# Will this change to a Trainium2 kernel pass its check?

The kernel runs 3 model parts in a row (vith, stable3, phimoe) on the 8 cores of one Trainium2 chip. It is written with Tile and Bass and kept as a source tree under src/, which a build step joins into one file. The check builds it, runs it in the instruction-level simulator with the race detector on, and compares the outputs with a reference. The source before the change passes.

## The change

~~~diff
--- a/src/common/sections.py
+++ b/src/common/sections.py
@@ -11,10 +11,10 @@
     ).split(),
     "second": (
         "eye low lowT sel eps st mv rcp y0 row3 rows4 w3 hn w_o3 cs sn P3a0 P3a1 P3b0 P3b1 part3 y1 qkT3 qk3 v3 mix3 inbox3 "
-        "mT3 rot turn h hall res slot places backs "
+        "mT3 rot turn h hall res "
     ).split(),
     "third": (
-        "eye sel colf y0 slot pick w_gate0 w_gate1 w_gate1b w_upm inbox3 w_dn_b w_dn_a0 w_dn_a1 hall y1b hid_rows sg hid4 hxT yx backs "
+        "eye sel colf y0 slot places pick w_gate0 w_gate1 w_gate1b w_upm inbox3 w_dn_b w_dn_a0 w_dn_a1 hall y1b hid_rows sg hid4 hxT yx backs "
         "res inbox4 y2 "
     ).split(),
 }
--- a/src/phimoe/finish.py
+++ b/src/phimoe/finish.py
@@ -10,13 +10,13 @@
     k.pool.wait_ge(k.s.d_free, after_d)
     src = k.t.yx[:, h * 1024 : h * 1024 + 1024]
     push(k, k.t.inbox4[:, h], src, (k.s.r_m, k.s.r_m2)[h], k.s.t_m, rearrange="R p (S n) -> S p R n", sizes={"S": 8})
-def combine(k, h, i, d):
+def combine(k, h, i, d, after_d):
     s, T, pe, dve = k.s, k.t, k.pe, k.dve
     out = k.pd[d % 2][:, 0, :128]
     if i == 0:
         pe.wait_ge((s.r_m, s.r_m2)[h], GAIN)
         dve.wait_ge(s.r_res, 2 * GAIN)
-    pe.wait_ge(s.d_free, max(d - 1, 0))
+    pe.wait_ge(s.d_free, max(d - 1, after_d))
     for r in range(8):
         op = pe.matmul(out, T.backs[:, r, i * 128 : i * 128 + 128], T.inbox4[:, h, r], start=r == 0, stop=r == 7)
     op.then_inc(s.d_full, 1)
--- a/src/phimoe/order.py
+++ b/src/phimoe/order.py
@@ -1,5 +1,5 @@
 from src.common import warm
-from src.phimoe import experts, finish, load
+from src.phimoe import experts, finish, load, route
 from src.stable3 import finish as stable3_finish
 def first_pass(k, a, d, y1b):
     load.late(k)
@@ -11,16 +11,18 @@
     stable3_finish.send_tile(k, 0, y1b, a)
     d = experts.units(k, d)
     a, d = experts.down(k, a, d, lambda *x: finish.send_experts(k, *x))
+    d = route.backs(k, d)
     a = stable3_finish.fold_tile(k, 1, a)
     stable3_finish.send_tile(k, 1, y1b, a)
     return a, d
 def some(k):
     return k.t.w_upm[:, 0].rearrange("p b n -> p (b n)")[:, :512]
 def output(k, a, d, y2):
-    warm.keep_d(k, d, some(k), 8)
+    ready = d
+    warm.keep_d(k, d, some(k), 6)
     for h in range(2):
         for i in range(2):
-            d = finish.combine(k, h, i, d)
+            d = finish.combine(k, h, i, d, ready)
         finish.send_output(k, h, d, y2)
     return a, d
 
--- a/src/stable3/order.py
+++ b/src/stable3/order.py
@@ -4,7 +4,6 @@
 from src.phimoe import finish as phimoe_finish
 from src.phimoe import load as phimoe_load
 from src.phimoe import norm as phimoe_norm
-from src.phimoe import route
 from src.stable3 import attend, finish, out_proj, qkv
 from src.vith import finish as vith_finish
 from src.vith import order as vith_order
@@ -26,6 +25,8 @@
     u = t + 1
     def also(place, a, d):
         return extra[place](a, d) if place in extra else (a, d)
+    def idle(d):
+        warm.keep_d(k, d, k.t.w3[:, 9].rearrange("p s c -> p (s c)")[:, :512], 1)
     a = rows = qkv.project(k, "qk", t, a)
     qkv.rotate(k, t, rows)
     d = qkv.project(k, "v", t, d, by=k.dve)
@@ -46,11 +47,14 @@
         phimoe_norm.give_credit(k, a)
         k.w3_read = a
     a, d = also("v_u", a, d)
+    idle(d)
     a = weighed = weights(k, t, a, lifted)
+    idle(d)
     a = cols = qkv.columns(k, u, a)
     a, d = also("weights", a, d)
     d = mixed = attend.values(k, t, d, weighed)
     a, d = also("values", a, d)
+    idle(d)
     d = attend.row_max(k, u, 0, d, cols)
     a = flipped = out_proj.flip_mix(k, t, a, mixed)
     d = scored = attend.row_max(k, u, 1, d, cols)
@@ -66,6 +70,7 @@
     a, d = chunk(k, t, 3, a, d, flipped, 0)
     a = flipped = out_proj.flip_mix(k, u, a, mixed)
     a, d = also("last", a, d)
+    idle(d)
     for c in range(4):
         a, d = chunk(k, u, c, a, d, flipped, c % 2)
         if t == 0 and c == 0:
@@ -105,11 +110,9 @@
     def rows_out(a, d):
         finish.send_rows(k, y1)
         return a, d
-    def backs(a, d):
-        return a, route.backs(k, d)
     def norm(a, d):
         phimoe_norm.root(k, 9, rows[0])
         phimoe_norm.send(k, 9)
         return a, d
-    return pair(k, 2, a, d, v=fold_low, qk=fold_high, v_u=rows_out, weights=norm, last=backs)
+    return pair(k, 2, a, d, v=fold_low, qk=fold_high, v_u=rows_out, weights=norm)
 
~~~

## Review

The diff drops slot, places and backs from the list "second" of sections.py, adds places to "third", where slot and backs already stand, and moves route.backs into first_pass. Which lines of src/ name backs, places, slot and pick, and so which code reads or writes them?

~~~text
$ grep -rnE '\b(backs|places|slot|pick)\b' src
src/stable3/order.py:108:    def backs(a, d):
src/stable3/order.py:109:        return a, route.backs(k, d)
src/stable3/order.py:114:    return pair(k, 2, a, d, v=fold_low, qk=fold_high, v_u=rows_out, weights=norm, last=backs)
src/stable3/finish.py:7:    slot = ring[n % 2]
src/stable3/finish.py:11:    sums(k, slot, T.inbox3, 1280 * h, 320, last=False)
src/stable3/finish.py:13:        op = pe.matmul(slot[chunk(c), 0, :320], T.eye[:96, rows], T.y0[:, 320 * c : 320 * c + 320], start=False, stop=True)
src/stable3/finish.py:18:        op = copy(T.y1[rows, lo : lo + 320], slot[chunk(c), 0, :320])
src/stable3/finish.py:22:    s, T, pe, act, slot = k.s, k.t, k.pe, k.act, k.pa[a % 2]
src/stable3/finish.py:27:            out, lo = slot[chunk(c), h, :320], 320 * c
src/stable3/finish.py:32:    act.copy(T.y1b[:, i], slot[:, :, :320]).then_inc(s.a_free, 1)
src/stable3/weights.py:23:    s, T, pe, act, slot = k.s, k.t, k.pe, k.act, k.pa[a % 2]
src/stable3/weights.py:31:            op = pe.matmul(slot[rows, b, :480], T.bcol[:, n, :], T.raw3[:, :, n // 10, n % 10, b * 160 : b * 160 + 160], start=n < 4, stop=n >= 16)
src/stable3/weights.py:34:    act.copy(T.row3[:], slot[:, :, :480]).then_inc(s.a_free, 1)
src/stable3/qkv.py:29:    slot, parts = ring[n % 2], {"qk": (0, 1), "v": (2,)}[part]
src/stable3/qkv.py:37:            pe.matmul(slot[:, u, :320], tokens, T.w3[:, j, x], start=j == 0, stop=False)
src/stable3/qkv.py:41:        op = pe.matmul(slot[:, u, :320], T.rows4[:], T.row3[:, :, x * 160 : x * 160 + 160], start=False, stop=True)
src/stable3/qkv.py:45:    heads = slot[:, : len(parts), :320].rearrange("p s (h e) -> p s h e", e=80)
src/common/flip.py:2:def blocks(slot, n, width):
src/common/flip.py:3:    return slot[:, 0, : n * width // 2].bitcast(BF).rearrange("p (n w) -> p n w", n=n)
src/common/sections.py:5:        "bcol rows4 angles raw3 w3 tmp3 alln hn w_o3 gates gates_f chosen chosen_b count route pick pick_g place_b slot places gates_all "
src/common/sections.py:14:        "mT3 rot turn h hall res slot places backs "
src/common/sections.py:17:        "eye sel colf y0 slot pick w_gate0 w_gate1 w_gate1b w_upm inbox3 w_dn_b w_dn_a0 w_dn_a1 hall y1b hid_rows sg hid4 hxT yx backs "
src/common/fold.py:4:def sums(k, slot, inbox, lo, width, last=True, sel=None):
src/common/fold.py:9:            op = k.pe.matmul(slot[chunk(c), 0, :width], sel[:, i, :], inbox[:, i, cols], start=i == 0, stop=i == 1 and last)
src/common/fold.py:12:    s, pe, dve, slot = k.s, k.pe, k.dve, k.pd[d % 2]
src/common/fold.py:15:    sums(k, slot, inbox, lo, width, sel=sel).then_inc(s.d_full, 1)
src/common/fold.py:18:        op = dve.tensor_tensor(out(c), slot[chunk(c), 0, :width], add(c), OP.add)
src/vith/norm2.py:52:    for lo, banks, width, move, eng, free, full, n, slot in (
src/vith/norm2.py:59:                op = pe.matmul(slot[:, b, x * 128 : x * 128 + 128], T.h2r[:, i, lo + b * width + x :: 10], T.eye[:], start=True, stop=True)
src/vith/norm2.py:62:        moved = slot[:, :banks, : width * 128].rearrange("p b (x n) -> p b x n", n=128)
src/vith/order.py:12:    slot, free = arena.deep(k, a + 1)
src/vith/order.py:15:        k.pe.matmul(slot[:, 0, :], k.t.eye[:], k.t.xs[:, 0, :512], start=True, stop=True)
src/vith/order.py:192:            d = route.places(k, d)
src/vith/embed.py:23:    slot, free = deep(k, a)
src/vith/embed.py:26:        op = flip(k, blocks(slot[:, u : u + 1], 5, 128), normed(k, t), ROWS, range(5 * u, 5 * u + 5), 10)
src/vith/embed.py:30:        op = act.copy(k.t.hT[:, 5 * u : 5 * u + 5, t * 128 : t * 128 + 128], blocks(slot[:, u : u + 1], 5, 128))
src/vith/qkv.py:7:    slot, free = ring(k, a)
src/vith/qkv.py:8:    out = slot[:, 0, : 160 * len(part)]
src/vith/qkv.py:24:    slot, free = deep(k, a)
src/vith/qkv.py:25:    out = blocks(slot, 4, 128)
(98 lines in all)
~~~

The grep showed route.places called at src/vith/order.py:192 and the old route.backs call at src/stable3/order.py:109, but the 98 hits were cut before src/phimoe, so backs writers stayed hidden. The diff calls route.backs in a new place; which tiles, counters and engines does src/phimoe/route.py use for places and backs?

~~~text
$ cat -n src/phimoe/route.py | sed -n '25,95p'
25	    pe.matmul(ps[:, 8:72], T.one_all[:], T.upper[:, :64], start=True, stop=True)
26	    pe.matmul(ps[:, 96:112], T.upper[:], T.chosen_all[:, 0], start=True, stop=True)
27	    pe.matmul(ps[:, 112:128], T.upper[:], T.chosen_all[:, 1], start=True, stop=False)
28	    pe.matmul(ps[:, 112:128], T.one_all[:], T.chosen_all[:, 0], start=False, stop=True)
29	    for x in range(2):
30	        op = pe.matmul(ps[64 * x : 64 * x + 64, 128:129], T.upper[:, :SLOTS], T.one_all[:, :1], start=True, stop=True)
31	    op.then_inc(s.d_full, 1)
32	    dve.wait_ge(s.d_full, d + 1)
33	    dve.tensor_scalar(T.slot[:, :1], ps[:, 128:129], 1.0, None, OP.add)
34	    dve.scalar_tensor_tensor(T.place_b[:], ps[:, 96:128].rearrange("p (i x) -> p i x", i=2), 1.0, T.chosen_all[:], OP.add, OP.mult)
35	    dve.tensor_copy(T.route[:, :4], ps[:, :4])
36	    dve.tensor_reduce(T.count[:], ps[:, 72:88], AX.X, OP.max).then_inc(s.gate, 1)
37	    dve.tensor_copy(T.route[:, 8:], ps[:, 8:72]).then_inc(s.d_free, 1)
38	    dve.wait_ge(s.d_free, d + 1)
39	    seat(k).then_inc(s.gate, 1)
40	    return d + 1
41	def seat(k):
42	    T, dve = k.t, k.dve
43	    row = T.route[:, 8:]
44	    for i in range(2):
45	        for x in range(2):
46	            c = slice(2 * i + x, 2 * i + x + 1)
47	            cols = slice(x * SLOTS, x * SLOTS + SLOTS)
48	            dve.tensor_scalar(T.pick[:, i, cols], row, T.route[:, c], T.chosen[:, c], OP.is_equal, OP.mult)
49	            op = dve.tensor_scalar(T.pick_g[:, i, cols], row, T.route[:, c], T.gates_f[:, c], OP.is_equal, OP.mult)
50	    return op
51	def flip_places(k, d):
52	    s, T, pe, dve = k.s, k.t, k.pe, k.dve
53	    out, gates = flipped(k.pd[d % 2])[:16].rearrange("p (i t) -> p i t", i=2), k.pd[d % 2][:, 1, :1]
54	    pe.wait_ge(s.gate, 4)
55	    pe.wait_ge(s.d_free, max(d - 1, 0))
56	    for i in range(2):
57	        pe.transpose(out[:, i, :], T.place_b[:, i, :], T.eye[:])
58	    for i in range(2):
59	        op = pe.matmul(gates, T.pick_g[:, i, :], T.one_all[:, :1], start=i == 0, stop=i == 1)
60	    op.then_inc(s.d_full, 1)
61	    dve.wait_ge(s.d_full, d + 1)
62	    dve.tensor_copy(T.slot[:, 1:], gates)
63	    dve.tensor_copy(T.places[:], out).then_inc(s.d_free, 1)
64	    return d + 1
65	def backs(k, d):
66	    s, T, pe, dve = k.s, k.t, k.pe, k.dve
67	    for r in range(0, 8, 4):
68	        slot = k.pd[d % 2]
69	        pe.wait_ge(s.d_free, max(d - 1, 0))
70	        for u in range(4):
71	            for x in range(2):
72	                expert = 2 * (r + u) + x
73	                rows = T.eye[:16, expert : expert + 1].to_broadcast([16, SLOTS])
74	                out = slot[64 * x : 64 * x + 64, u // 2, u % 2 * 256 : u % 2 * 256 + 256]
75	                op = pe.matmul(out, rows, T.places[:].rearrange("p i t -> p (i t)"), start=True, stop=True)
76	        op.then_inc(s.d_full, 1)
77	        dve.wait_ge(s.d_full, d + 1)
78	        found = T.backs[:, r : r + 4].rearrange("p (b u) t -> p b (u t)", b=2)
79	        dve.tensor_scalar(found, slot[:], T.slot[:, :1], None, OP.is_equal).then_inc(s.d_free, 1)
80	        d += 1
81	    return d
82	def flipped(slot, n=256):
83	    return slot[:, 0, : n // 2].bitcast(BF)
84	def flip_back(k, slot):
85	    out = flipped(slot).rearrange("p (i t) -> p i t", i=2)
86	    for i in range(2):
87	        op = k.pe.transpose(out[:, i, :], k.t.pick_g[:, i, :], k.t.eye[:])
88	    return op
~~~

route.py:65-81 showed that backs reads places, slot and eye and writes backs by the DVE, with the PE filling pd, raising d by 2. Hazards: places or slot overlaid or moved before the later read; backs overlaid on live bytes; pd order and counts. From the hunk in sections.py, what are the lists, and how are names carried between sections?

~~~text
$ cat -n src/common/sections.py | sed -n '1,80p'
1	TILES = {
2	    "vith": (
3	        "eye low lowT one_row sel sel2 cols colf eps st mv rcp upper one_all zero b_qkv row_qkv bcol_a hT xn xn2 w_raw w_qkv xs qk v "
4	        "qkT P w_o w_up w_down own b_o b_down xo got mix mT h2 h2T x1 all2 h2r hid0 hid1 part0 part1 part2 inbox y0 n1 nT row3 "
5	        "bcol rows4 angles raw3 w3 tmp3 alln hn w_o3 gates gates_f chosen chosen_b count route pick pick_g place_b slot places gates_all "
6	        "chosen_all w_gate0 w_gate1 w_gate1b w_upm cs sn qk3 v3 mix3 "
7	    ).split(),
8	    "first": (
9	        "eye low lowT sel eps st mv rcp x1 inbox y0 n1 nT row3 rows4 w3 alln hn w_o3 w_upm cs sn P3a0 P3a1 P3b0 P3b1 part3 "
10	        "qkT3 qk3 v3 mix3 inbox3 mT3 rot turn w_dn_a0 w_dn_b "
11	    ).split(),
12	    "second": (
13	        "eye low lowT sel eps st mv rcp y0 row3 rows4 w3 hn w_o3 cs sn P3a0 P3a1 P3b0 P3b1 part3 y1 qkT3 qk3 v3 mix3 inbox3 "
14	        "mT3 rot turn h hall res slot places backs "
15	    ).split(),
16	    "third": (
17	        "eye sel colf y0 slot pick w_gate0 w_gate1 w_gate1b w_upm inbox3 w_dn_b w_dn_a0 w_dn_a1 hall y1b hid_rows sg hid4 hxT yx backs "
18	        "res inbox4 y2 "
19	    ).split(),
20	}
21	def tiles(k, name):
22	    return [getattr(k.t, n)[:] for n in TILES[name]] + [p[:] for p in k.pa + k.pd]
23	def marked(k, name, mark):
24	    k.pe.sem_inc(mark, 1)
25	    return {(mark, 1): tiles(k, name)}
26	def finished(k, name, a, d):
27	    return {use: tiles(k, name) for use in ((k.s.a_full, a), (k.s.a_free, a), (k.s.d_full, d), (k.s.d_free, d))}
~~~

sections.py:22-27 turns each list into tile views and maps uses of semaphores to them; it does not show who reads the map or where the memory lies. Which lines of src/ call tiles, marked or finished, place these tiles at offsets, or call backs, combine, first_pass and keep_d?

~~~text
$ grep -rnE '"(backs|places|slot|eye|inbox4|y2|w3|hall|hid_rows|yx|hxT|w_dn_a0)|\b(backs|places|slot|hid4|yx) ?=|sections|sections\.|finished\(|marked\(|tiles\(|keep_d\(|first_pass|combine\(|T\.places|t\.places|\.backs' src
src/stable3/order.py:109:        return a, route.backs(k, d)
src/stable3/plan.py:9:    "w3": (31744, (128, 10, 3, 320), BF, 2, 7),
src/stable3/finish.py:7:    slot = ring[n % 2]
src/stable3/finish.py:22:    s, T, pe, act, slot = k.s, k.t, k.pe, k.act, k.pa[a % 2]
src/stable3/weights.py:4:def combine(k, j):
src/stable3/weights.py:23:    s, T, pe, act, slot = k.s, k.t, k.pe, k.act, k.pa[a % 2]
src/schedule.py:2:from src.common.sections import finished, marked
src/schedule.py:25:    y2 = [nc.dram_tensor(f"y2_{h}", [256, 1024], BF) for h in range(2)]
src/schedule.py:32:        done |= marked(k, "vith", s.mark_v)
src/schedule.py:37:        done |= marked(k, "first", s.mark_f)
src/schedule.py:43:        done |= marked(k, "second", s.mark_s)
src/schedule.py:49:        a, d = phimoe.first_pass(k, a, d, y1[1:])
src/schedule.py:52:        done |= finished(k, "third", a, d)
src/common/warm.py:6:def keep_d(k, d, data, count):
src/common/sections.py:3:        "eye low lowT one_row sel sel2 cols colf eps st mv rcp upper one_all zero b_qkv row_qkv bcol_a hT xn xn2 w_raw w_qkv xs qk v "
src/common/sections.py:9:        "eye low lowT sel eps st mv rcp x1 inbox y0 n1 nT row3 rows4 w3 alln hn w_o3 w_upm cs sn P3a0 P3a1 P3b0 P3b1 part3 "
src/common/sections.py:13:        "eye low lowT sel eps st mv rcp y0 row3 rows4 w3 hn w_o3 cs sn P3a0 P3a1 P3b0 P3b1 part3 y1 qkT3 qk3 v3 mix3 inbox3 "
src/common/sections.py:17:        "eye sel colf y0 slot pick w_gate0 w_gate1 w_gate1b w_upm inbox3 w_dn_b w_dn_a0 w_dn_a1 hall y1b hid_rows sg hid4 hxT yx backs "
src/common/sections.py:21:def tiles(k, name):
src/common/sections.py:23:def marked(k, name, mark):
src/common/sections.py:25:    return {(mark, 1): tiles(k, name)}
src/common/sections.py:26:def finished(k, name, a, d):
src/common/sections.py:27:    return {use: tiles(k, name) for use in ((k.s.a_full, a), (k.s.a_free, a), (k.s.d_full, d), (k.s.d_free, d))}
src/common/consts.py:4:    "eye": (0, (128, 128), BF, 0, 8),
src/common/fold.py:12:    s, pe, dve, slot = k.s, k.pe, k.dve, k.pd[d % 2]
src/vith/order.py:105:            warm.keep_d(k, d, k.t.qkT[:, 0, :512], 2)
src/vith/order.py:120:    warm.keep_d(k, d, k.t.qkT[:, 0, :512], 5)
src/vith/order.py:126:        weights.combine(k, j)
src/vith/order.py:129:    warm.keep_d(k, d, k.t.qkT[:, 0, :512], 2)
src/vith/order.py:144:    warm.keep_d(k, d, some, 8)
src/vith/order.py:162:                weights.combine(k, 2 + f // 2)
src/vith/order.py:170:            weights.combine(k, j)
src/vith/order.py:174:            weights.combine(k, 8 + f // 2)
src/phimoe/experts.py:67:        eng, free, full, n, slot = ring(k, q, a, d)
src/phimoe/experts.py:78:    s, T, pe, act, slot = k.s, k.t, k.pe, k.act, k.pa[a % 2]
src/phimoe/experts.py:106:        eng, free, full, n, slot = ring(k, c + 1, a, d)
src/phimoe/route.py:63:    dve.tensor_copy(T.places[:], out).then_inc(s.d_free, 1)
src/phimoe/route.py:68:        slot = k.pd[d % 2]
src/phimoe/route.py:75:                op = pe.matmul(out, rows, T.places[:].rearrange("p i t -> p (i t)"), start=True, stop=True)
src/phimoe/route.py:78:        found = T.backs[:, r : r + 4].rearrange("p (b u) t -> p b (u t)", b=2)
(57 lines in all)
~~~

The grep showed the layout tuples such as src/stable3/plan.py:9 with an offset and two numbers after the dtype, and schedule.py:32-52 as the users of marked and finished; combine in finish.py fell past the cut. How do the sections follow each other in src/schedule.py, beginning from those calls?

~~~text
$ cat -n src/schedule.py | sed -n '1,65p'
1	from src.common.exchange import SENT, TO_FIRST
2	from src.common.sections import finished, marked
3	from src.common.types import BF
4	from src.phimoe import further
5	from src.phimoe import order as phimoe
6	from src.stable3 import order as stable3
7	from src.vith import order as vith
8	def settle(k):
9	    s, pool = k.s, k.pool
10	    vith_sends = (s.t_mix, 2), (s.t_h20, 1), (s.t_h2, 3), (s.t_n, 2), (s.t_p0, 2), (s.t_p1, 2), (s.t_p2, 2)
11	    other_sends = (s.t_q0, 4), (s.t_q1, 4), (s.t_h, 1), (s.t_m, 2), (s.t_y, 10), (s.t_cr, 4), (s.hello, 1)
12	    for sem, n in vith_sends + other_sends:
13	        pool.wait_ge(sem, SENT * n)
14	def store(k, out, src):
15	    k.nc.sync.dma_start(out=out, in_=src, cond=k.pid == 0)
16	def store_rows(k, out, rows, c):
17	    store(k, *(x.rearrange("(a b c) n -> b a (c n)", b=16, c=c) for x in (out, rows[:, :])))
18	def store_group(k, out, u, rows, c):
19	    store_rows(k, out[256 * u : 256 * u + 256, :], rows, c)
20	    k.tc.no_sync_barrier()
21	def run(k):
22	    tc, nc, s, outs = k.tc, k.nc, k.s, k.outs
23	    y0 = [nc.dram_tensor(f"y0_{u}", [256, 1280], BF) for u in range(3)]
24	    y1 = [nc.dram_tensor(f"y1_{g}", [n, 2560], BF) for g, n in enumerate((256, 128, 128))]
25	    y2 = [nc.dram_tensor(f"y2_{h}", [256, 1024], BF) for h in range(2)]
26	    done = {(s.r_y01, TO_FIRST): [y0[1][:, :]]}
27	    with tc.tile_critical(name="vith", done=done):
28	        a, d = vith.front(k)
29	        a, d = vith.attention(k, a, d)
30	        a, d = vith.owner(k, a, d)
31	        a, d = vith.mlp_groups(k, a, d, y0)
32	        done |= marked(k, "vith", s.mark_v)
33	    store_group(k, outs[0], 1, y0[1], 4)
34	    done = {(s.r_y00, TO_FIRST): [y0[0][:, :]], (s.r_y02, TO_FIRST): [y0[2][:, :]]}
35	    with tc.tile_critical(name="first", done=done):
36	        a, d = stable3.first(k, a, d, y0)
37	        done |= marked(k, "first", s.mark_f)
38	    for u in (2, 0):
39	        store_group(k, outs[0], u, y0[u], 4)
40	    done = {(s.r_y10, TO_FIRST): [y1[0][:, :]]}
41	    with tc.tile_critical(name="second", done=done):
42	        a, d = stable3.second(k, a, d, y1[0])
43	        done |= marked(k, "second", s.mark_s)
44	    store_group(k, outs[1], 0, y1[0], 2)
45	    done = {(s.r_y20, TO_FIRST): [y2[0][:, :]], (s.r_y21, TO_FIRST): [y2[1][:, :]]}
46	    done |= {(s.r_y11, TO_FIRST): [y1[1][:, :]], (s.r_y12, TO_FIRST): [y1[2][:, :]]}
47	    done |= {(s.t_m, 2 * SENT): [y1[1][:, :]]}
48	    with tc.tile_critical(name="third", done=done):
49	        a, d = phimoe.first_pass(k, a, d, y1[1:])
50	        a, d = phimoe.output(k, a, d, y2)
51	        settle(k)
52	        done |= finished(k, "third", a, d)
53	    for i in range(2):
54	        store_rows(k, outs[1][256 + 128 * i : 384 + 128 * i, :], y1[1 + i], 2)
55	    halves = [outs[2][:, 1024 * h : 1024 * h + 1024] for h in range(2)]
56	    for h in range(2):
57	        store(k, halves[h][:, :128].rearrange("(i p) n -> p i n", i=2), k.t.y2[:, h])
58	    for h in range(2):
59	        store(k, halves[h][:, 128:], y2[h][:, 128:])
60	    (count,) = nc.values_load_multi_w_load_instructions(
61	        k.t.count[0:1, 0:1], min_val=0, max_val=256, skip_runtime_bounds_check_because="a count of 256 tokens", bass_reorder=False
62	    )[1]
63	    further.passes(k, count, y2, outs[2])
64	    k.close.close()
~~~

route.py and sections.py do not place the tiles; src/stable3/plan.py:9 and src/common/consts.py:4 show the form of the placing tuples. Which offsets, shapes and the two trailing numbers does each such tuple in src/ hold, so that bytes of places, slot and backs can be set against neighbours?

~~~text
$ grep -rnE '^ +"(backs|places|slot|place_b|pick|pick_g|gates_all|chosen_all|route|hn|w3|w_upm|w_dn_[a-z0-9]+|hid_rows|hid4|sg|hxT|yx|inbox3|inbox4|y1b|hall|res|colf|w_o3|w_gate0|w_gate1|w_gate1b|cs|sn|turn|rot|h|mT3|part3|P3a0|P3a1)": \(' src
src/stable3/plan.py:5:    "cs": (15616, (128, 4, 20), BF, 0, 7),
src/stable3/plan.py:6:    "sn": (15776, (128, 4, 20), BF, 0, 7),
src/stable3/plan.py:9:    "w3": (31744, (128, 10, 3, 320), BF, 2, 7),
src/stable3/plan.py:12:    "hn": (200576, (128, 10, 512), BF, 4, 7),
src/stable3/plan.py:13:    "w_o3": (16384, (128, 3, 2560), BF, 5, 7),
src/stable3/plan.py:14:    "P3a0": (162816, (128, 2, 384), BF, 5, 7),
src/stable3/plan.py:15:    "P3a1": (55040, (128, 2, 384), BF, 5, 7),
src/stable3/plan.py:21:    "part3": (152576, (128, 2, 2560), BF, 6, 7),
src/stable3/plan.py:23:    "y1b": (20480, (128, 2, 2, 320), BF, 8, 9),
src/stable3/plan.py:25:    "inbox3": (165376, (128, 2, 2560), BF, 5, 9),
src/stable3/plan.py:26:    "mT3": (175616, (128, 2, 3, 128), BF, 5, 7),
src/stable3/plan.py:27:    "rot": (210816, (128, 2, 8, 20), F32, 5, 7),
src/stable3/plan.py:28:    "turn": (2848, (128, 2, 8, 20), F32, 5, 7),
src/common/consts.py:12:    "colf": (1408, (128, 117), F32, 0, 8),
src/phimoe/plan.py:6:    "gates_all": (8896, (128, 2, 16), BF, 0, 8),
src/phimoe/plan.py:7:    "chosen_all": (8960, (128, 2, 16), BF, 4, 8),
src/phimoe/plan.py:12:    "route": (11936, (128, 72), F32, 4, 8),
src/phimoe/plan.py:13:    "pick": (12224, (128, 2, 128), BF, 4, 8),
src/phimoe/plan.py:14:    "pick_g": (12736, (128, 2, 128), BF, 4, 8),
src/phimoe/plan.py:15:    "place_b": (13248, (128, 2, 16), BF, 4, 8),
src/phimoe/plan.py:16:    "slot": (13312, (128, 2), F32, 4, 9),
src/phimoe/plan.py:17:    "places": (14144, (16, 2, 128), BF, 4, 9),
src/phimoe/plan.py:18:    "w_gate0": (75776, (128, 16, 448), BF, 3, 8),
src/phimoe/plan.py:19:    "w_gate1": (90112, (128, 12, 448), BF, 3, 8),
src/phimoe/plan.py:20:    "w_gate1b": (100864, (128, 4, 448), BF, 4, 8),
src/phimoe/plan.py:21:    "w_upm": (104448, (128, 2, 16, 448), BF, 4, 8),
src/phimoe/plan.py:22:    "w_dn_b": (62720, (128, 3, 2048), BF, 7, 8),
src/phimoe/plan.py:23:    "w_dn_a0": (190336, (128, 2, 2048), BF, 7, 8),
src/phimoe/plan.py:24:    "w_dn_a1": (39936, (128, 2, 2048), BF, 8, 8),
src/phimoe/plan.py:25:    "h": (58624, (64, 2048), BF, 7, 7),
src/phimoe/plan.py:26:    "hall": (31744, (128, 2, 2048), BF, 8, 8),
src/phimoe/plan.py:27:    "hid_rows": (4768, (128, 512), BF, 8, 8),
src/phimoe/plan.py:28:    "sg": (48128, (128, 448), F32, 8, 8),
src/phimoe/plan.py:29:    "hid4": (29696, (128, 4, 128), BF, 8, 8),
src/phimoe/plan.py:30:    "hxT": (25600, (128, 16, 128), BF, 8, 8),
src/phimoe/plan.py:31:    "yx": (16384, (128, 2048), BF, 8, 9),
src/phimoe/plan.py:32:    "backs": (50944, (128, 8, 256), BF, 7, 9),
src/phimoe/plan.py:33:    "inbox4": (200576, (128, 2, 8, 128), BF, 8, 9),
src/phimoe/plan.py:34:    "res": (177152, (128, 2, 256), BF, 7, 9),
~~~

The plans show places at 14144 and slot at 13312 with numbers 4 and 9, backs at 50944 ending at 55040, and w3 from 31744 to 50944. A hazard is that idle calls keep_d in src/common/warm.py: which pd slot does it write, and behind which wait?

~~~text
$ cat -n src/common/warm.py | sed -n '1,30p'
1	def start(k, count):
2	    k.pe.wait_ge(k.s.cst, 2)
3	    k.pe.wait_ge(k.s.cst_d, 1)
4	    for _ in range(count):
5	        k.pe.matmul(k.pd[1][:, 0, :128], k.t.eye[:], k.t.eye[:], start=True, stop=True)
6	def keep_d(k, d, data, count):
7	    k.pe.wait_ge(k.s.d_free, max(d - 1, 0))
8	    for _ in range(count):
9	        k.pe.matmul(k.pd[d % 2][:, 0, :], k.t.eye[:], data, start=True, stop=True)
10	def table(k, fn):
11	    k.act.wait_ge(k.s.cst_d, 1)
12	    k.act.activation(k.t.mv[:, 0, 7:8], k.t.eps[:, 0:1], fn)
~~~

warm.py:6-9 shows keep_d waiting for d_free of d-1 and overwriting bank 0 of pd[d % 2] from the PE. Hazards: an idle that overwrites a pd slot still read, that reads w3 late, or that blocks the PE. From the stable3/order.py hunks, what do d, w3 and k.w3_read hold around each idle?

~~~text
$ cat -n src/stable3/order.py | sed -n '8,87p'
8	from src.stable3 import attend, finish, out_proj, qkv
9	from src.vith import finish as vith_finish
10	from src.vith import order as vith_order
11	def chunk(k, i, c, a, d, held, ring):
12	    n = out_proj.project(k, i, c, (a, d)[ring], held, ring)
13	    a, d = (a, n) if ring else (n, d)
14	    if c % 2:
15	        out_proj.send(k, i, c // 2, a, d)
16	    return a, d
17	def scores(k, i, a, d, cols):
18	    for b in range(2):
19	        d = attend.row_max(k, i, b, d, cols)
20	    return d
21	def weights(k, i, a, lifted):
22	    for b in range(2):
23	        a = attend.weights(k, i, b, a, lifted)
24	    return a
25	def pair(k, t, a, d, **extra):
26	    u = t + 1
27	    def also(place, a, d):
28	        return extra[place](a, d) if place in extra else (a, d)
29	    a = rows = qkv.project(k, "qk", t, a)
30	    qkv.rotate(k, t, rows)
31	    d = qkv.project(k, "v", t, d, by=k.dve)
32	    d = also("v", a, d)[1]
33	    qkv.project(k, "qk", u, a + 1, range(5))
34	    cols = qkv.columns(k, t, a)
35	    if t == 0:
36	        warm.table(k, FN.Exp)
37	    a = rows = qkv.project(k, "qk", u, a + 1, range(5, 10))
38	    a, d = also("qk", a, d)
39	    d = scored = scores(k, t, a, d, cols)
40	    a, d = also("scores", a, d)
41	    qkv.project(k, "v", u, a, range(6))
42	    qkv.rotate(k, u, rows)
43	    d = lifted = attend.lift_tile(k, t, d, scored)
44	    a = qkv.project(k, "v", u, a, range(6, 10))
45	    if t == 2:
46	        phimoe_norm.give_credit(k, a)
47	        k.w3_read = a
48	    a, d = also("v_u", a, d)
49	    a = weighed = weights(k, t, a, lifted)
50	    a = cols = qkv.columns(k, u, a)
51	    a, d = also("weights", a, d)
52	    d = mixed = attend.values(k, t, d, weighed)
53	    a, d = also("values", a, d)
54	    d = attend.row_max(k, u, 0, d, cols)
55	    a = flipped = out_proj.flip_mix(k, t, a, mixed)
56	    d = scored = attend.row_max(k, u, 1, d, cols)
57	    a, d = also("mix", a, d)
58	    a, d = chunk(k, t, 0, a, d, flipped, 0)
59	    d = lifted = attend.lift_tile(k, u, d, scored)
60	    if t == 0:
61	        k.act.wait_ge(k.s.t_p0, 2 * SENT)
62	    a, d = chunk(k, t, 1, a, d, flipped, 1)
63	    a = weighed = weights(k, u, a, lifted)
64	    a, d = chunk(k, t, 2, a, d, flipped, 1)
65	    d = mixed = attend.values(k, u, d, weighed)
66	    a, d = chunk(k, t, 3, a, d, flipped, 0)
67	    a = flipped = out_proj.flip_mix(k, u, a, mixed)
68	    a, d = also("last", a, d)
69	    for c in range(4):
70	        a, d = chunk(k, u, c, a, d, flipped, c % 2)
71	        if t == 0 and c == 0:
72	            qkv.order_tokens(k, 1)
73	    return a, d
74	def first(k, a, d, y0):
75	    def second_rows(a, d):
76	        d = vith_order.fold(k, 1, d)
77	        vith_finish.norm_stats(k, 8, 1, d)
78	        return a, d
79	    def second_center(a, d):
80	        vith_finish.norm_center(k, 8, 1)
81	        return a, d
82	    def second_columns(a, d):
83	        return a, vith_finish.flip_group(k, 8, 1, d)
84	    def third_rows(a, d):
85	        return a, vith_order.fold(k, 2, d)
86	    phimoe_load.middle_b(k)
87	    a, d = pair(k, 0, a, d, v=second_rows, scores=second_center, values=second_columns, last=third_rows)
~~~

stable3/order.py:45-68 showed d as the next pd use at each idle and k.w3_read set at line 47 when t == 2, before w3 would be read again by idle. Hazards left include w3 bytes refilled after that point, slot or places changed before backs, and pd slots. Who uses w3_read, give_credit, slot, places, sg or d_free?

~~~text
$ grep -rnE 'w3_read|give_credit|T\.slot|t\.slot|T\.places|backs|T\.sg|\.sg\b|d_free|t\.hall|T\.hall' src/phimoe
src/phimoe/experts.py:12:            yield slot[:, 0, j * 128 : j * 128 + 128], T.hall[:, i, 4 * q + j :: 16], T.pick[:, i, :], i == 0, i == 1
src/phimoe/experts.py:62:    return ((k.act, s.a_free, s.a_full, a, k.pa[a % 2]), (k.dve, s.d_free, s.d_full, d, k.pd[d % 2]))[q % 2]
src/phimoe/experts.py:80:    for q, (free, n) in enumerate(((s.a_free, a - 1), (s.d_free, d - 1), (s.a_free, a), (s.d_free, d))):
src/phimoe/experts.py:85:    act.activation(T.sg[:], slot[:, 0, :UNITS], FN.Silu).then_inc(s.a_free, 1)
src/phimoe/experts.py:89:    pe.wait_ge(s.d_free, max(d - 1, 0))
src/phimoe/experts.py:93:    dve.tensor_tensor(T.hid_rows[:, :UNITS], T.sg[:], k.pd[d % 2][:, 0, :UNITS], OP.mult).then_inc(s.d_free, 1)
src/phimoe/experts.py:97:    k.pe.wait_ge(s.d_free, d)
src/phimoe/experts.py:100:    flipped_units(k, k.dve.tensor_copy, k.pd[d % 2]).then_inc(s.d_free, 1)
src/phimoe/experts.py:104:    k.pe.wait_ge(k.s.d_free, d)
src/phimoe/experts.py:110:        out, gate = k.t.yx[:, c * 512 : c * 512 + 512], k.t.slot[:, 1:]
src/phimoe/norm.py:4:def give_credit(k, after_a):
src/phimoe/norm.py:18:    push(k, k.t.hall[:], k.t.h[ROWS, :], k.s.r_h, k.s.t_h, repeat="R (i p) n -> S (R p) i n", sizes={"i": 2})
src/phimoe/route.py:8:    dve.wait_ge(s.d_free, after_d)
src/phimoe/route.py:18:    pe.wait_ge(s.d_free, max(d - 1, 0))
src/phimoe/route.py:33:    dve.tensor_scalar(T.slot[:, :1], ps[:, 128:129], 1.0, None, OP.add)
src/phimoe/route.py:37:    dve.tensor_copy(T.route[:, 8:], ps[:, 8:72]).then_inc(s.d_free, 1)
src/phimoe/route.py:38:    dve.wait_ge(s.d_free, d + 1)
src/phimoe/route.py:55:    pe.wait_ge(s.d_free, max(d - 1, 0))
src/phimoe/route.py:62:    dve.tensor_copy(T.slot[:, 1:], gates)
src/phimoe/route.py:63:    dve.tensor_copy(T.places[:], out).then_inc(s.d_free, 1)
src/phimoe/route.py:65:def backs(k, d):
src/phimoe/route.py:69:        pe.wait_ge(s.d_free, max(d - 1, 0))
src/phimoe/route.py:75:                op = pe.matmul(out, rows, T.places[:].rearrange("p i t -> p (i t)"), start=True, stop=True)
src/phimoe/route.py:78:        found = T.backs[:, r : r + 4].rearrange("p (b u) t -> p b (u t)", b=2)
src/phimoe/route.py:79:        dve.tensor_scalar(found, slot[:], T.slot[:, :1], None, OP.is_equal).then_inc(s.d_free, 1)
src/phimoe/plan.py:32:    "backs": (50944, (128, 8, 256), BF, 7, 9),
src/phimoe/further.py:18:    k.act.activation(T.sg[:], pa[1][:, 0, :UNITS], FN.Silu)
src/phimoe/further.py:19:    k.dve.tensor_tensor(T.hid_rows[:, :UNITS], T.sg[:], pd[1][:, 0, :UNITS], OP.mult)
src/phimoe/finish.py:10:    k.pool.wait_ge(k.s.d_free, after_d)
src/phimoe/finish.py:19:    pe.wait_ge(s.d_free, max(d - 1, 0))
src/phimoe/finish.py:21:        op = pe.matmul(out, T.backs[:, r, i * 128 : i * 128 + 128], T.inbox4[:, h, r], start=r == 0, stop=r == 7)
src/phimoe/finish.py:24:    dve.tensor_tensor(T.y2[:, h, i], out, T.res[:, i, h * 128 : h * 128 + 128], OP.add).then_inc(s.d_free, 1)
src/phimoe/finish.py:27:    k.pool.wait_ge(k.s.d_free, after_d)
src/phimoe/load.py:46:    k.sp.wait_ge(k.s.a_full, k.w3_read)
~~~

The grep showed slot and places written in src/phimoe at route.py:33, 62 and 63 alone among its hits, sg written by ACT at experts.py:85, and SP waiting on w3_read at load.py:46. Still open is whether DVE or ACT holds pd across idle. From the order.py calls, who reads pd and raises d_free in stable3/attend.py?

~~~text
$ cat -n src/stable3/attend.py | sed -n '1,75p'
1	from src.common.flip import blocks
2	from src.common.softmax import exp_scores, lift, multiply, neg_max, weigh
3	from src.common.types import AX
4	from src.stable3.config import HEADS
5	def tile(x, h, i):
6	    return x[:, h, i * 128 : i * 128 + 128]
7	def weights_of(k, i, b):
8	    T = k.t
9	    return ((T.P3a0, T.P3a1), (T.P3b0, T.P3b1))[i % 2][b]
10	def row_max(k, i, b, d, after_a):
11	    T, ps, n = k.t, k.pd[d % 2], (i + 1) * 128
12	    k.pe.wait_ge(k.s.a_free, after_a)
13	    pieces = []
14	    for x in range(2):
15	        h = 2 * b + x
16	        pieces.append((ps[:, x, :n], tile(T.qkT3, h, i), T.qkT3[:, HEADS + h, :n], True, False))
17	        pieces.append((ps[:, x, n - 128 : n], T.eye[:], T.low[:], False, True))
18	    return neg_max(k, d, pieces, ps[:, :, :n], T.qk3[:, i, 2 * b : 2 * b + 2, 80], AX.X)
19	def lift_tile(k, i, d, scored):
20	    T, flat = k.t, blocks(k.pd[d % 2], 4, 128)
21	    return lift(k, d, max(scored, d - 1), flat, [T.qk3[:, i, h, :] for h in range(HEADS)], flat, T.qkT3[:, :HEADS, i * 128 : i * 128 + 128])
22	def weights(k, i, b, a, after_d):
23	    T, ps, n = k.t, k.pa[a % 2], (i + 1) * 128
24	    k.pe.wait_ge(k.s.d_free, after_d)
25	    pieces = []
26	    for x in range(2):
27	        h = 2 * b + x
28	        for j in range(i + 1):
29	            pieces.append((ps[:, x, j * 128 : j * 128 + 128], tile(T.qkT3, HEADS + h, j), tile(T.qkT3, h, i), True, j < i))
30	        pieces.append((ps[:, x, n - 128 : n], T.eye[:], T.lowT[:], False, True))
31	    return exp_scores(k, a, pieces, [(weights_of(k, i, b)[:, :, :n], ps[:, :, :n])])
32	def values(k, i, d, after_a):
33	    s, T, pe = k.s, k.t, k.pe
34	    sums = k.pd[d % 2][:, 0, :324].rearrange("p (h e) -> p h e", e=81)
35	    pe.wait_ge(s.a_free, after_a)
36	    pe.wait_ge(s.d_free, max(d - 1, 0))
37	    pieces = [(sums[:, h, :], tile(weights_of(k, i, h // 2), h % 2, j), T.v3[:, j, h, :], j == 0, j == i) for h in range(HEADS) for j in range(i + 1)]
38	    multiply(k, pieces).then_inc(s.d_full, 1)
39	    return weigh(k, d, 4 + i, sums, 4, T.mix3[:, i, :320].rearrange("p (h e) -> p h e", e=80))
~~~

attend.py showed values waiting for d_free of d-1 before pd[d % 2] at line 36, the same wait as idle; neg_max and lift were not shown. From the experts.py hits at lines 62-110: does sg follow a PE matmul on pa, and does down leave d counting each pd use before backs?

~~~text
$ cat -n src/phimoe/experts.py | sed -n '60,125p'
60	def ring(k, q, a, d):
61	    s = k.s
62	    return ((k.act, s.a_free, s.a_full, a, k.pa[a % 2]), (k.dve, s.d_free, s.d_full, d, k.pd[d % 2]))[q % 2]
63	def gather(k, a, d):
64	    s = k.s
65	    k.pe.wait_ge(s.r_h, GAIN)
66	    for q in range(4):
67	        eng, free, full, n, slot = ring(k, q, a, d)
68	        k.pe.wait_ge(free, max(n - 1, 0))
69	        multiply(k, gather_pieces(k, slot, q)).then_inc(full, 1)
70	        eng.wait_ge(full, n + 1)
71	        gathered(k, eng, slot, q).then_inc(free, 1)
72	        a, d = a + (q % 2 == 0), d + q % 2
73	    return a, d
74	def clear(k):
75	    k.dve.memset(k.t.hid_rows[:, UNITS:], 0.0)
76	    k.dve.memset(k.t.hid4[:64, 3, 64:], 0.0)
77	def gates(k, a, d):
78	    s, T, pe, act, slot = k.s, k.t, k.pe, k.act, k.pa[a % 2]
79	    landed(k, pe, "up17")
80	    for q, (free, n) in enumerate(((s.a_free, a - 1), (s.d_free, d - 1), (s.a_free, a), (s.d_free, d))):
81	        pe.wait_ge(free, n)
82	        op = multiply(k, unit_pieces(k, slot, "gate", range(4 * q, 4 * q + 4)))
83	    op.then_inc(s.a_full, 1)
84	    act.wait_ge(s.a_full, a + 1)
85	    act.activation(T.sg[:], slot[:, 0, :UNITS], FN.Silu).then_inc(s.a_free, 1)
86	    return a + 1
87	def hidden(k, d, after_a):
88	    s, T, pe, dve = k.s, k.t, k.pe, k.dve
89	    pe.wait_ge(s.d_free, max(d - 1, 0))
90	    multiply(k, unit_pieces(k, k.pd[d % 2], "up")).then_inc(s.d_full, 1)
91	    dve.wait_ge(s.a_free, after_a)
92	    dve.wait_ge(s.d_full, d + 1)
93	    dve.tensor_tensor(T.hid_rows[:, :UNITS], T.sg[:], k.pd[d % 2][:, 0, :UNITS], OP.mult).then_inc(s.d_free, 1)
94	    return d + 1
95	def units(k, d):
96	    s = k.s
97	    k.pe.wait_ge(s.d_free, d)
98	    flip_units(k, k.pd[d % 2]).then_inc(s.d_full, 1)
99	    k.dve.wait_ge(s.d_full, d + 1)
100	    flipped_units(k, k.dve.tensor_copy, k.pd[d % 2]).then_inc(s.d_free, 1)
101	    return d + 1
102	def down(k, a, d, send):
103	    landed(k, k.pe, "dn13")
104	    k.pe.wait_ge(k.s.d_free, d)
105	    for c in range(4):
106	        eng, free, full, n, slot = ring(k, c + 1, a, d)
107	        k.pe.wait_ge(free, max(n - 1, 0))
108	        multiply(k, down_pieces(k, slot, c)).then_inc(full, 1)
109	        eng.wait_ge(full, n + 1)
110	        out, gate = k.t.yx[:, c * 512 : c * 512 + 512], k.t.slot[:, 1:]
111	        if eng is k.act:
112	            op = eng.activation(out, slot[:, 0, :], FN.Copy, scale=gate)
113	        else:
114	            op = eng.tensor_scalar(out, slot[:, 0, :], gate, None, OP.mult)
115	        op.then_inc(free, 1)
116	        a, d = a + c % 2, d + (c % 2 == 0)
117	        if c % 2:
118	            send(c // 2, a, d)
119	    return a, d
~~~

experts.py showed ACT writing sg after a PE matmul raises a_full at lines 83-85, and down raising d with each DVE release at lines 115-116. Open are the pd releases in neg_max and lift, imported by attend.py from src/common/softmax.py. Do these raise d_free after their last pd read, and what does each d use wait for?

~~~text
$ cat -n src/common/softmax.py | sed -n '1,65p'
1	from src.common.types import FN, OP, SCALE
2	def multiply(k, pieces):
3	    for out, lhsT, rhs, start, stop in pieces:
4	        op = k.pe.matmul(out, lhsT, rhs, start=start, stop=stop)
5	    return op
6	def neg_max(k, d, pieces, scores, out, axis):
7	    s = k.s
8	    k.pe.wait_ge(s.d_free, max(d - 1, 0))
9	    multiply(k, pieces).then_inc(s.d_full, 1)
10	    k.dve.wait_ge(s.d_full, d + 1)
11	    k.dve.tensor_reduce(out, scores, axis, OP.max, negate=True).then_inc(s.d_free, 1)
12	    return d + 1
13	def lift(k, d, after, blocks, sources, moved, out):
14	    s = k.s
15	    k.pe.wait_ge(s.d_free, after)
16	    for i, src in enumerate(sources):
17	        op = k.pe.transpose(blocks[:, i, :], src, k.t.eye[:])
18	    op.then_inc(s.d_full, 1)
19	    k.dve.wait_ge(s.d_full, d + 1)
20	    k.dve.tensor_copy(out, moved).then_inc(s.d_free, 1)
21	    return d + 1
22	def exp_scores(k, a, pieces, moves):
23	    s = k.s
24	    k.pe.wait_ge(s.a_free, max(a - 1, 0))
25	    multiply(k, pieces).then_inc(s.a_full, 1)
26	    k.act.wait_ge(s.a_full, a + 1)
27	    for out, scores in moves:
28	        op = k.act.activation(out, scores, FN.Exp, scale=SCALE)
29	    op.then_inc(s.a_free, 1)
30	    return a + 1
31	def weigh(k, d, n, sums, count, out):
32	    s, dve = k.s, k.dve
33	    r = k.t.rcp[:, n % 2, :count]
34	    dve.wait_ge(s.d_full, d + 1)
35	    dve.reciprocal(r, sums[:, :, 80]).then_inc(s.rv, 1)
36	    dve.wait_ge(s.rv, n + 1)
37	    dve.tensor_tensor(out, sums[:, :, :80], r.unsqueeze(2).to_broadcast([128, count, 80]), OP.mult).then_inc(s.d_free, 1)
38	    return d + 1
~~~

softmax.py:11, 20 and 37 show the DVE raising d_free at its last read of pd, so the release question is answered for neg_max, lift and weigh. Open points include load.py:46, whose targets were not read, and out_proj and finish code. Does the check accept the changed kernel?

## Verdict

1. The change moves route.backs from the place "last" of pair(k, 2) to after experts.down, adds idle matmuls, and makes combine wait for d_free of ready.
2. Memory: plan.py keeps slot and places with lifetimes 4-9 and backs 7-9. backs fills 50944 to 55040 (8*256*2 = 4096), where w3 ends at 50944 and P3a1 starts at 55040. The src/phimoe grep showed slot and places written at route.py:33, 62 and 63.
3. backs before combine: the early call once gave distance. Now first_pass returns d after both groups, and route.py:79 raises d_free once per group, so d_free >= ready covers both writes. Each use counted by ready is issued before it, so the wait can be met.
4. idle and pd: warm.py:7 waits for d - 1, which frees the previous user of pd[d % 2]; softmax.py:11, 20 and 37 release after the last read.
5. idle and w3, the weightiest risk: it reads past k.w3_read (order.py:47). w3[:, 9] starts at 31744 + 9*3*320*2 = 49024 and the read ends at 50048. hall ends at 39936 and w_dn_a1 at 48128, both below. sg (48128 to 49920) overlaps, but ACT writes it after a later PE matmul (experts.py:83-85).
6. Open: the loads after load.py:46 were not read; they likely fill w_dn_a1. The kernel likely passes.

Forecast: passes.

## The check

~~~text
tile_stack_vith_stable3_phimoe.py: 45 modules, 1944 lines
Relative error of output 0 in the simulator: 3.501e-03
Relative error of output 1 in the simulator: 5.018e-03
Relative error of output 2 in the simulator: 6.049e-03
1 passed
~~~

## What the pass rests on

The check passed with three relative errors, so the answer passes holds; the targets of the loads after load.py:46 remain unread. The wait in combine for d_free of ready orders the last backs write. Does fold_tile or send_tile in src/stable3/finish.py, which stands between backs and combine, give the PE another wait on the DVE?

~~~text
$ cat -n src/stable3/finish.py | sed -n '1,55p'
1	from src.common.exchange import GAIN, credit, to_first
2	from src.common.fold import chunk, sums
3	from src.stable3.out_proj import arrived
4	def fold_rows(k, h, n):
5	    s, T, pe, rows = k.s, k.t, k.pe, slice(32, 64)
6	    eng, copy, free, full, ring = ((k.dve, k.dve.tensor_copy, s.d_free, s.d_full, k.pd), (k.act, k.act.copy, s.a_free, s.a_full, k.pa))[h]
7	    slot = ring[n % 2]
8	    for i in range(2):
9	        pe.wait_ge(arrived(k, i)[h], GAIN)
10	    pe.wait_ge(free, max(n - 1, 0))
11	    sums(k, slot, T.inbox3, 1280 * h, 320, last=False)
12	    for c in range(4):
13	        op = pe.matmul(slot[chunk(c), 0, :320], T.eye[:96, rows], T.y0[:, 320 * c : 320 * c + 320], start=False, stop=True)
14	    op.then_inc(full, 1)
15	    eng.wait_ge(full, n + 1)
16	    for c in range(4):
17	        lo = 1280 * h + 320 * c
18	        op = copy(T.y1[rows, lo : lo + 320], slot[chunk(c), 0, :320])
19	    op.then_inc(free, 1)
20	    return n + 1
21	def fold_tile(k, i, a):
22	    s, T, pe, act, slot = k.s, k.t, k.pe, k.act, k.pa[a % 2]
23	    pe.wait_ge(s.a_free, max(a - 1, 0))
24	    for h in range(2):
25	        pe.wait_ge(arrived(k, i)[h], 2 * GAIN)
26	        for c in range(4):
27	            out, lo = slot[chunk(c), h, :320], 320 * c
28	            pe.matmul(out, T.sel[:, i, :], T.inbox3[:, i, 1280 * h + lo : 1280 * h + lo + 320], start=True, stop=False)
29	            op = pe.matmul(out, T.eye[:96, 64:96], T.y0[:, lo : lo + 320], start=False, stop=True)
30	    op.then_inc(s.a_full, 1)
31	    act.wait_ge(s.a_full, a + 1)
32	    act.copy(T.y1b[:, i], slot[:, :, :320]).then_inc(s.a_free, 1)
33	    return a + 1
34	def give_credit(k, after_a, after_d):
35	    k.pool.wait_ge(k.s.a_free, after_a)
36	    k.pool.wait_ge(k.s.d_free, after_d)
37	    credit(k, k.s.cr2)
38	def send_rows(k, y1):
39	    dst = y1[:, :].rearrange("(i r p) n -> r i p n", i=2, r=8)
40	    for rank, send in to_first(k):
41	        send(dst[rank], k.t.y1[32:64, :], k.s.r_y10, k.s.t_y)
42	def send_tile(k, i, y1, after_a):
43	    k.pool.wait_ge(k.s.a_free, after_a)
44	    dst = y1[i][:, :].rearrange("(r p) (h c n) -> r c p h n", r=8, h=2, c=4)
45	    for rank, send in to_first(k):
46	        for c in range(4):
47	            lo = 32 * c + 16 * i
48	            send(dst[rank, c], k.t.y1b[lo : lo + 16, i], (k.s.r_y11, k.s.r_y12)[i], k.s.t_y, quarter=c)
~~~

What stands in src/phimoe/finish.py around combine and send_output, and does the PE get the order with the second backs write from any other wait there?

~~~text
$ cat -n src/phimoe/finish.py | sed -n '1,40p'
1	from src.common.exchange import GAIN, push, to_first
2	from src.common.types import OP
3	from src.phimoe.config import ROWS
4	def send_input(k):
5	    for h in range(2):
6	        dst, src = k.t.res[:, :, h * 128 : h * 128 + 128], k.t.y1[ROWS, h * 1024 : h * 1024 + 1024]
7	        push(k, dst, src, k.s.r_res, k.s.t_y, rearrange="R (i p) (S n) -> S (R p) i n", sizes={"i": 2, "S": 8})
8	def send_experts(k, h, after_a, after_d):
9	    k.pool.wait_ge(k.s.a_free, after_a)
10	    k.pool.wait_ge(k.s.d_free, after_d)
11	    src = k.t.yx[:, h * 1024 : h * 1024 + 1024]
12	    push(k, k.t.inbox4[:, h], src, (k.s.r_m, k.s.r_m2)[h], k.s.t_m, rearrange="R p (S n) -> S p R n", sizes={"S": 8})
13	def combine(k, h, i, d, after_d):
14	    s, T, pe, dve = k.s, k.t, k.pe, k.dve
15	    out = k.pd[d % 2][:, 0, :128]
16	    if i == 0:
17	        pe.wait_ge((s.r_m, s.r_m2)[h], GAIN)
18	        dve.wait_ge(s.r_res, 2 * GAIN)
19	    pe.wait_ge(s.d_free, max(d - 1, after_d))
20	    for r in range(8):
21	        op = pe.matmul(out, T.backs[:, r, i * 128 : i * 128 + 128], T.inbox4[:, h, r], start=r == 0, stop=r == 7)
22	    op.then_inc(s.d_full, 1)
23	    dve.wait_ge(s.d_full, d + 1)
24	    dve.tensor_tensor(T.y2[:, h, i], out, T.res[:, i, h * 128 : h * 128 + 128], OP.add).then_inc(s.d_free, 1)
25	    return d + 1
26	def send_output(k, h, after_d, y2):
27	    k.pool.wait_ge(k.s.d_free, after_d)
28	    dst = y2[h][:, :].rearrange("(i p) (r n) -> r p i n", i=2, r=8)
29	    for rank, send in to_first(k):
30	        send(dst[rank], k.t.y2[:, h], (k.s.r_y20, k.s.r_y21)[h], k.s.t_y, own=False)
~~~

finish.py:16-21 shows that the PE otherwise waits for r_m or r_m2 and d_free of d - 1, and fold_tile waits for a_free and arrivals, so for the first combine no other wait read there counts the second backs write. Which lines of lib/concourse name RaceCondition, SemaphoreRace or the race detector?

~~~text
$ grep -rnE 'RaceCondition|race detect|vector clock|happens.before|SemaphoreRace' lib/concourse
(library or docs, not printed)
~~~

With backs now just ahead of combine, the wait at finish.py:19 is the one that names ready. Does the check fail when that wait falls back to d - 1?

At src/phimoe/finish.py:19 after_d makes the first combine wait until d_free reaches ready, so the DVE has finished the second write of backs (route.py:79, blocks 4 to 7). With max(d - 1, 0) the PE waits for ready - 1, which covers the first group alone. The waits read for r_m, a_free and arrivals do not count the second write, so the PE should read T.backs[:, 4:8] unordered, and the race detector should name a data race on backs.

~~~diff
--- a/src/phimoe/finish.py
+++ b/src/phimoe/finish.py
@@ -16,7 +16,7 @@
     if i == 0:
         pe.wait_ge((s.r_m, s.r_m2)[h], GAIN)
         dve.wait_ge(s.r_res, 2 * GAIN)
-    pe.wait_ge(s.d_free, max(d - 1, after_d))
+    pe.wait_ge(s.d_free, max(d - 1, 0))
     for r in range(8):
         op = pe.matmul(out, T.backs[:, r, i * 128 : i * 128 + 128], T.inbox4[:, h, r], start=r == 0, stop=r == 7)
     op.then_inc(s.d_full, 1)
~~~

The build should pass and the run should stop with RaceCondition: a PE matmul of combine at src/phimoe/finish.py:21 likely reads backs against the DVE write at src/phimoe/route.py:79.

~~~text
tile_stack_vith_stable3_phimoe.py: 45 modules, 1944 lines
E   concourse.bass_interp.WorkerRaceCondition: Worker process crashed during simulation: 3 (exit code 1), 4 (exit code 1), 5 (exit code 1), 6 (exit code 1), 8 (exit code 1)
E   Worker 3 raised bass_rust.RaceCondition: Single-core race (core 2)
E   READ(timed_kernel/backs_200) without proper synchronization with prior op WRITE(timed_kernel/backs_200) which is DVE instruction #252, but this READ is only synchronized with DVE instructions through #251.
E   Prior Instruction I-13088 : DVE TensorScalarPtr wait:S[d_full]>=76 out=[dt.bfloat16@timed_kernel/backs_200_set+1024:[[2048, 128], [1, 1024]]] in=[dt.float32@pd1_set:[[1024, 128], [1, 1024]], dt.float32@timed_kernel/slot_184_set:[[2, 128], [1, 1]]] op0=AluOpType.is_equal reverse0=False op1=AluOpType.bypass reverse1=False apply_transpose=False is_tensor_scalar_addr=False is_scalar_tensor_tensor=False is_tensor_tensor_scan=False negate_second_output=False  update:S[d_free]++1 layer=timed_kernel
E   Current Instruction I-16391 :  PE Matmult out=[dt.float32@pd0_set:[[1024, 128], [1, 128]]] in=[dt.bfloat16@timed_kernel/inbox4_201_set+512:[[2048, 128], [1, 128]], dt.bfloat16@timed_kernel/backs_200_set+1024:[[2048, 128], [1, 128]]] start_tensor_calc=False stop_tensor_calc=False tile_size=(128, 128) tile_position=(0, 0)  layer=timed_kernel
E   Prior WRITE AP: PhysicalAccessPattern(ap=[[2048, 128], [1, 1024]], offset=1024, dtype=dt.bfloat16, dynamic_ap_info=None, memref='timed_kernel/backs_200', memsetref='timed_kernel/backs_200_set', shape_register=None, bass_ap=None)
E   Current READ AP: PhysicalAccessPattern(ap=[[2048, 128], [1, 128]], offset=1024, dtype=dt.bfloat16, dynamic_ap_info=None, memref='timed_kernel/backs_200', memsetref='timed_kernel/backs_200_set', shape_register=None, bass_ap=None)
E   Shadow view of prior WRITE:2145
E   Shadow view of current READ:925
E   Prior Instruction Traceback:
E     File "test_sim_stack_vith_stable3_phimoe.py", line 1161, in test_tile_stack_vith_stable3_phimoe
E       _rtest()
E     File "test_sim_stack_vith_stable3_phimoe.py", line 867, in test_tile_stack_vith_stable3_phimoe
E       _ret = tile_stack_vith_stable3_phimoe_kernel(tc, ins, outs)
E     File "src/main.py:13, in tile_stack_vith_stable3_phimoe_kernel
E       schedule__run(common_kernel__open_kernel(tc, ins, outs))
E     File "src/schedule.py:49, in schedule__run
E       a, d = phimoe_order__first_pass(k, a, d, y1[1:])
E     File "src/phimoe/order.py:14, in phimoe_order__first_pass
E       d = phimoe_route__backs(k, d)
E     File "src/phimoe/route.py:79, in phimoe_route__backs
E       dve.tensor_scalar(found, slot[:], T.slot[:, :1], None, common_types__OP.is_equal).then_inc(s.d_free, 1)
E   Current Instruction Traceback:
E     File "test_sim_stack_vith_stable3_phimoe.py", line 1161, in test_tile_stack_vith_stable3_phimoe
E       _rtest()
E     File "test_sim_stack_vith_stable3_phimoe.py", line 867, in test_tile_stack_vith_stable3_phimoe
E       _ret = tile_stack_vith_stable3_phimoe_kernel(tc, ins, outs)
E     File "src/main.py:13, in tile_stack_vith_stable3_phimoe_kernel
E       schedule__run(common_kernel__open_kernel(tc, ins, outs))
E     File "src/schedule.py:50, in schedule__run
E       a, d = phimoe_order__output(k, a, d, y2)
E     File "src/phimoe/order.py:25, in phimoe_order__output
E       d = phimoe_finish__combine(k, h, i, d, ready)
E     File "src/phimoe/finish.py:21, in phimoe_finish__combine
E       op = pe.matmul(out, T.backs[:, r, i * 128 : i * 128 + 128], T.inbox4[:, h, r], start=r == 0, stop=r == 7)
E   caused by RuntimeError: in instruction I-16391: OpDebugInfo(OpDebugInfoData { op_name: None, tensorizer_id: None, filename: Some("tile_stack_vith_stable3_phimoe.py"), lineno: Some(677), bass_funcname: Some("phimoe_finish__combine"), kernel_name: Some("test_tile_stack_vith_stable3_phimoe:timed_kernel"), 
E   (The other workers' errors are in this exception's `raised`, and on stderr.)
1 failed
~~~

## Why

In the changed kernel, route.backs runs in first_pass after experts.down, and its second group writes T.backs[:, 4:8] from the DVE (src/phimoe/route.py:79) as the last use that ready counts. The first combine waits at src/phimoe/finish.py:19 for d_free to reach ready, which includes that write; with this wait the check passed. With the wait cut to d - 1, the run stopped with RaceCondition: on worker 3 the PE matmul at finish.py:21 read backs while synchronized with the DVE only through instruction #251, and the write was #252. The runs do not isolate the idle matmuls or the new lists in sections.py.

In these runs the PE read of backs held where the awaited d_free count included the DVE's second write, and failed where it stopped one short.

Read before the verdict: src/phimoe/route.py:25-95, src/common/sections.py:1-80, src/schedule.py:1-65, src/common/warm.py:1-30, src/stable3/order.py:8-87, src/stable3/attend.py:1-75, src/phimoe/experts.py:60-125, src/common/softmax.py:1-65.
